# Will this change to a Trainium2 kernel pass its check?

The kernel runs 3 model parts in a row (pe, gru, lumina) on the 8 cores of one Trainium2 chip. It is written with Tile and Bass and kept as a source tree under src/, which a build step joins into one file. The check builds it, runs it in the instruction-level simulator with the race detector on, and compares the outputs with a reference. The source before the change passes.

## The change

~~~diff
--- a/src/gru/section.py
+++ b/src/gru/section.py
@@ -10,7 +10,7 @@
 BIASES = ((), (), (), (0, 1), (2, 3), (4,))
 def section(tc, a, t, k, ins, stream, tk):
     nc = tc.nc
-    s = Sems(tc, "g", own="ho yg yl yu lw fs dw fin", pe="pb pr pz pn pl pu dn fm bt yr", act="r z n da rl rp yc", dve="dv h t1 t2 zh on hb hm fy y st fi fo hr rs lf")
+    s = Sems(tc, "g", own="ho yg pl yu fs dw fin", pe="pb pr pz pn pu dn fm bt yr", act="r z n da rl rp yc", dve="dv h t1 t2 zh on hb hm fy y st fi fo hr rs lf lw yl")
     done = {}
     a.used.clear()
     with tc.tile_critical(name="gru", done=done):
@@ -71,11 +71,14 @@
         s.dn.up(mlp.spread_e(nc, a, t, stream, tk))
         s.dn.wait(nc.scalar, len(FREES) + 1)
         mlp.store_scale(nc, a, t, s)
+        s.fs.wait(nc.sync, 1)
+        for part in (1, 2):
+            tk["lw_o"] += l_load.w_o(nc, t, ins, stream, part)
         fold.second_half(nc, t, s, stream, tk, range(3, 6))
         s.bt.wait(nc.vector, 1)
         s.fs.up(fold.store(nc, a, t))
         mlp.finish_e(nc, a, t, s)
-        early = [(s.yg, ["y_g"]), (s.ho, ["hn_own"]), (s.yl, [0]), (s.yu, ["gyl", 1]), (s.lw, ["lwqkv"]), (s.fs, ["lbias", "lbv", "lwraw"]), (s.dw, ["w_down", "lw_oa"])]
+        early = [(s.yg, ["y_g"]), (s.ho, ["hn_own"]), (s.yu, ["gyl", 0, 1]), (s.fs, ["lwqkv", "lbias", "lbv", "lwraw"]), (s.dw, ["w_down"])]
         close(nc, a, s, done, "dve act pe pool", early)
 def loads(nc, t, s, ins, stream, tk):
     sp = nc.sync
--- a/src/lumina/load.py
+++ b/src/lumina/load.py
@@ -22,13 +22,14 @@
     k["lg"] += [stream.load(sp, t["lgp"][:, 64 * j : 64 * j + 64], ins[f"lumina_g_{x}n"][:].partition_broadcast(1)) for j, x in enumerate("qk")]
     k["lcs"] = [x for j, name in enumerate(("lumina_cos", "lumina_sin")) for x in rope.load(stream, sp, ins[name], t["lcs"], j, ((0, 2),))]
     return k
-def mlp_down(nc, t, ins, stream):
+def mlp_down(nc, t, ins, stream, half):
     w = ins["lumina_w_down"].rearrange("(r p m) n -> p r (m n)", r=8, m=4)
     out = t["lw_down"][:, :, :].rearrange("p (r m) n -> p r (m n)", r=8)
-    return {"lw_down": [stream.load(nc.sync, out[:, 4 * i : 4 * i + 4, :], w[:, 4 * i : 4 * i + 4, :]) for i in range(2)]}
+    four = slice(4 * half, 4 * half + 4)
+    return stream.load(nc.sync, out[:, four, :], w[:, four, :])
 def own_mod5(nc, t, every, pid):
     flat = every.rearrange("r o f -> (r o f)")[5 * c.D : 6 * c.D].unsqueeze(0)
-    nc.sync.dma_start(out=t["lm5row"][:, :], in_=flat[:, bass.ds(pid * 192, 192)])
+    nc.sync.dma_start(out=t["lm5row"][:, :], in_=flat[:, bass.ds(pid % 4 * 384, 384)])
 def gate_up(nc, t, ins, stream, i):
     name, m = ("gate", "up")[i % 2], i // 2
     w = ins["lumina_w_" + name].rearrange("(p c) n -> p c n", c=c.K)
@@ -36,8 +37,8 @@
 def w_o(nc, t, ins, stream, part):
     w = ins["lumina_w_o"].rearrange("(s d) n -> d s n", d=192)
     if part < 2:
-        return [stream.load(nc.sync, t["lw_oa"][:, i, :], w[0:128, i, :], max_dma_last_dim=SHORT) for i in range(4 * part, 4 * part + 4)]
-    return [stream.load((nc.sync, nc.gpsimd)[odd], t["lw_ob"][64 * odd : 64 * odd + 64, :, :], w[128:192, odd::2, :]) for odd in range(2)]
+        return [stream.load(nc.sync, t[f"lw_o{part}"][:, i, :], w[0:128, 4 * part + i, :], max_dma_last_dim=SHORT) for i in range(4)]
+    return [stream.load((nc.sync, nc.scalar)[odd], t["lw_ob"][64 * odd : 64 * odd + 64, :, :], w[128:192, odd::2, :]) for odd in range(2)]
 def rows(nc, t, every, stream):
     flat = every.rearrange("r o f -> (r o f)")[2 * c.D : 5 * c.D]
     return {"mod_rows": [stream.load(nc.sync, t["lmods"][:, 0:3, :], flat.rearrange("(j g f) -> g j f", j=3, g=4))]}
--- a/src/lumina/mlp.py
+++ b/src/lumina/mlp.py
@@ -3,15 +3,16 @@
 from src.lumina import config as c
 AF = mybir.ActivationFunctionType
 ALU = mybir.AluOpType
-PIECES = range(8)
+CHUNKS, STEPS = range(4), range(8)
+OUT, HALF = 384, 192
 def wires(tc):
     left = tc.alloc_semaphore("hid_left")
-    return [Wire(tc, f"hid{j}", left) for j in PIECES]
+    return [Wire(tc, f"hid{m}", left) for m in CHUNKS]
 def hidden(nc, a, t, s, stream, tk, k):
     if k == 0:
         for ticket in tk["lw_gu"]:
             stream.need(nc.tensor, ticket)
-    u, m = k // 4, k % 4
+    m, u = k // 2, k % 2
     s.sg.wait(nc.tensor, k - 1)
     s.hd.wait(nc.tensor, k - 1)
     for i, name in enumerate(("lw_gate", "lw_up")):
@@ -19,32 +20,33 @@
         for ch in range(c.K):
             last = nc.tensor.matmul(out, lhsT=t[name][:, ch, m::4], rhs=t["lh2_all"][:, :, ch, 16 * u : 16 * u + 16], start=ch == 0, stop=ch == c.K - 1)
         s.pg.up(last)
-def gate(t, k):
-    return t["lsg"][:, k % 4, 128 * (k // 4) : 128 * (k // 4) + 128]
 def silu(nc, a, t, s, k):
     s.pg.wait(nc.scalar, 2 * k + 1)
-    s.sg.up(nc.scalar.activation(gate(t, k), a.bank(2 * (k % 2), 128), AF.Silu))
+    s.sg.up(nc.scalar.activation(t["lsg"][:, k, :], a.bank(2 * (k % 2), 128), AF.Silu))
 def multiply(nc, a, t, s, k):
+    m, u = k // 2, k % 2
     s.sg.wait(nc.vector, k + 1)
     s.pg.wait(nc.vector, 2 * k + 2)
-    s.hd.up(nc.vector.tensor_tensor(out=t["lhid"][:, k, :], in0=a.bank(2 * (k % 2) + 1, 128), in1=gate(t, k), op=ALU.mult))
-def send(nc, t, s, wire, k):
-    s.hd.wait(nc.gpsimd, k + 1)
-    wire.put(nc, t["lhid_all"][:, k, :, :], t["lhid"][:, k, :], repeat="R p f -> S p R f")
-def down(nc, a, t, s, stream, tk, wire, k):
+    four = lambda x: x.unsqueeze(1).broadcast_to([128, 4, 128])
+    s.hd.up(nc.vector.tensor_tensor(out=t["lhid"][:, m, 4 * u : 4 * u + 4, :], in0=four(a.bank(2 * (k % 2) + 1, 128)), in1=four(t["lsg"][:, k, :]), op=ALU.mult))
+def send(nc, t, s, wire, m):
+    s.hd.wait(nc.gpsimd, 2 * m + 2)
+    wire.put(nc, t["lhid_all"][:, m, :, :], t["lhid"][:, m, :, :], rearrange="R p S f -> S p R f")
+def down(nc, a, t, s, stream, tk, wire, m):
     for ticket in tk["lw_down"]:
         stream.need(nc.tensor, ticket)
     wire.need(nc.tensor)
-    m = k % 4
-    for r in range(8):
-        last = nc.tensor.matmul(a.bank(4 + k // 4, 192), lhsT=t["lhid_all"][:, k, r, :], rhs=t["lw_down"][:, 4 * r + m, :], start=m + r == 0, stop=m + r == 10)
-    if m == 3:
-        s.pd.up(last)
-def finish(nc, a, t, s, u, x):
+    for h in range(2):
+        for r in range(8):
+            last = nc.tensor.matmul(a.bank(4 + h, HALF), lhsT=t["lhid_all"][:, m, r, :], rhs=t["lw_down"][:, 4 * r + m, HALF * h : HALF * h + HALF], start=m + r == 0, stop=m + r == 10)
+        if m == 3:
+            s.pd.up(last)
+def finish(nc, a, t, s, x):
     v = nc.vector
-    s.pd.wait(v, s.pd.count())
-    if u == 0:
-        x.need(v)
-    s.yt.wait(v, s.yt.up(v.tensor_tensor(out=t["lyt"][:, :], in0=a.bank(4 + u, 192), in1=t["lm5"][:, :], op=ALU.mult)))
-    s.y.up(v.tensor_tensor(out=t[f"ly{u}"][:, :], in0=t["lx_all"][:, u, :], in1=t["lyt"][:, :], op=ALU.add))
+    x.need(v)
+    for h in range(2):
+        cols = slice(HALF * h, HALF * h + HALF)
+        s.pd.wait(v, h + 1)
+        s.yt.wait(v, s.yt.up(v.tensor_tensor(out=t["lyt"][:, cols], in0=a.bank(4 + h, HALF), in1=t["lm5"][:, cols], op=ALU.mult)))
+        s.y.up(v.tensor_tensor(out=t["ly"][:, cols], in0=t["lx_all"][:, cols], in1=t["lyt"][:, cols], op=ALU.add))
 
--- a/src/lumina/mod.py
+++ b/src/lumina/mod.py
@@ -54,7 +54,7 @@
     s.mr.up(nc.scalar.copy(t[f"mod{2 + i}"][:, :], a.bank(5 + i, c.W)))
 def spread_own(nc, a, t, s):
     s.m1.wait(nc.tensor, 1)
-    s.mp.up(nc.tensor.matmul(a.bank(6, 192), lhsT=t["lone"][:, :], rhs=t["lm5row"][:, :], start=True, stop=True))
+    s.mp.up(nc.tensor.matmul(a.bank(6, c.W), lhsT=t["lone"][:, :], rhs=t["lm5row"][:, :], start=True, stop=True))
     s.mp.wait(nc.scalar, s.mp.count())
-    s.mr.up(nc.scalar.copy(t["lm5"][:, :], a.bank(6, 192)))
+    s.mr.up(nc.scalar.copy(t["lm5"][:, :], a.bank(6, c.W)))
 
--- a/src/lumina/out.py
+++ b/src/lumina/out.py
@@ -1,11 +1,11 @@
 from src.common.first import to_first
-from src.lumina import config as c
-HALF, COLS = c.D // 2, c.D // 8
-def send(tc, t, u, body):
-    out = t[f"lout{u}"]
-    to_first(tc, [(lambda rank: out[:, COLS * rank : COLS * rank + COLS], t[f"ly{u}"][:, :])], [out[:, :]], f"y2_{u}", body)
-def store(nc, t, out, u, here):
+from src.lumina.mlp import OUT
+def send(tc, t, body):
+    outs = t["lout0"], t["lout1"]
+    place = lambda rank: outs[rank // 4][:, OUT * (rank % 4) : OUT * (rank % 4) + OUT]
+    to_first(tc, [(place, t["ly"][:, :])], [x[:, :] for x in outs], "y2", body)
+def store(nc, t, out, here):
     rows = out.rearrange("(n p) d -> p n d", n=2)
-    nc.sync.dma_start(out=rows[:, u, 0:HALF], in_=t[f"lout{u}"][:, 0:HALF], cond=here[0])
-    nc.scalar.dma_start(out=rows[:, u, HALF:], in_=t[f"lout{u}"][:, HALF:], cond=here[1])
+    for u, queue in enumerate((nc.sync, nc.scalar)):
+        queue.dma_start(out=rows[:, u, :], in_=t[f"lout{u}"][:, :], cond=here[u])
 
--- a/src/lumina/plan.py
+++ b/src/lumina/plan.py
@@ -26,16 +26,21 @@
     "lwqkv": ("D", 31744, (128, 6, 576), BF),
 }
 PLAN = {
-    "lw_oa": ("A", 0, (128, 8, 1536), BF),
-    "lw_ob": ("A", 24576, (128, 4, 1536), BF),
+    "lw_o0": ("A", 0, (128, 4, 1536), BF),
+    "lw_o1": ("B", 27648, (128, 4, 1536), BF),
+    "lw_ob": ("B", 39936, (128, 4, 1536), BF),
     "lw_gate": ("B", 0, (128, 12, 512), BF),
     "lw_up": ("B", 12288, (128, 12, 512), BF),
-    "lw_down": ("A", 36864, (128, 32, 192), BF),
-    "lxs": ("A", 49152, (32, 8, 192), F32),
-    "lout1": ("A", 55296, (128, 1536), BF),
+    "lw_down": ("A", 36864, (128, 32, 384), BF),
+    "lout1": ("A", 61440, (128, 1536), BF),
     "lmods": ("C", 0, (4, 4, 384), F32),
     "lgroup": ("C", 6144, (4, 128), F32),
     "lone": ("C", 6656, (1, 128), F32),
+    "lm5row": ("C", 7168, (1, 384), F32),
+    "lrb": ("C", 8704, (128, 4, 32), BF),
+    "lperm": ("C", 8960, (128, 128), F32),
+    "lxs": ("C", 9472, (128, 384), F32),
+    "lyt": ("C", 11008, (128, 384), F32),
     "mod2": ("D", 4096, (128, 384), F32),
     "mod3": ("D", 5632, (128, 384), F32),
     "mod4": ("D", 7168, (128, 384), F32),
@@ -59,21 +64,17 @@
     "lnmT": ("A", 54432, (128, 256), BF),
     "lrc": ("A", 54944, (128, 3, 256), F32),
     "lsend": ("A", 58016, (128, 8, 2, 32), BF),
-    "lrecv": ("B", 43008, (128, 8, 2, 32), BF),
-    "lrb": ("A", 60064, (128, 4, 32), BF),
-    "lmodh": ("B", 27648, (128, 384), F32),
-    "lh2": ("B", 29184, (128, 384), BF),
-    "lh2_own": ("B", 29952, (128, 12, 32), BF),
-    "lh2_all": ("B", 30720, (128, 8, 12, 32), BF),
-    "lsg": ("B", 36864, (128, 4, 256), F32),
-    "lhid": ("B", 40960, (128, 8, 128), BF),
-    "lhid_all": ("B", 44032, (128, 8, 8, 128), BF),
+    "lrecv": ("B", 52224, (128, 8, 2, 32), BF),
+    "lh2_all": ("A", 12288, (128, 8, 12, 32), BF),
+    "lsg": ("A", 18432, (128, 8, 128), F32),
+    "lhid": ("A", 22528, (128, 4, 8, 128), BF),
+    "lmodh": ("A", 30720, (128, 384), F32),
+    "lh2": ("A", 32256, (128, 384), BF),
+    "lh2_own": ("A", 33024, (128, 12, 32), BF),
+    "lhid_all": ("B", 44032, (128, 4, 8, 128), BF),
     "lout0": ("B", 60416, (128, 1536), BF),
-    "ly0": ("B", 63488, (128, 192), BF),
-    "ly1": ("B", 63872, (128, 192), BF),
-    "lyt": ("B", 64256, (128, 192), F32),
-    "lx_all": ("B", 24576, (128, 2, 192), F32),
-    "lm5": ("B", 26112, (128, 192), F32),
-    "lm5row": ("B", 26880, (1, 192), F32),
+    "ly": ("B", 63488, (128, 384), BF),
+    "lx_all": ("B", 24576, (128, 384), F32),
+    "lm5": ("B", 26112, (128, 384), F32),
 }
 
--- a/src/lumina/proj.py
+++ b/src/lumina/proj.py
@@ -12,7 +12,7 @@
         if i == 8:
             s.rb.wait(nc.tensor, 1)
         left = t["lrecv"][:, i, 0, :] if i < 8 else t["lrb"][:, i - 8, :]
-        w = t["lw_oa"][:, i, :] if i < 8 else t["lw_ob"][:, i - 8, :]
+        w = t[("lw_o0", "lw_o1", "lw_ob")[i // 4]][:, i % 4, :]
         for g in range(4):
             last = nc.tensor.matmul(a.bank(0, c.W, rows=slice(32 * g, 32 * g + 32)), lhsT=left, rhs=w[:, c.W * g : c.W * g + c.W], start=i == 0, stop=i == 11, skip_group_check=True)
     s.pj.up(last)
@@ -24,9 +24,13 @@
     s.xt.wait(v, 1)
     s.xm.up(v.tensor_tensor(out=t["lxm"][:, :], in0=t["gyl"][:, :], in1=t["lt32"][:, :], op=ALU.add))
     s.xm.wait(v, 1)
-def unfold(nc, t, s):
-    s.xm.wait(nc.scalar, 1)
-    s.rp.wait(nc.scalar, 1)
-    for g in range(4):
-        s.xs.up(nc.scalar.copy(t["lxs"][:, 2 * g : 2 * g + 2, :].rearrange("p s f -> p (s f)"), t["lxm"][32 * g : 32 * g + 32, :]))
+def permutation(nc, t, k, s):
+    cut = lambda x, pattern: x.rearrange(pattern, g=4, t=2)
+    s.pr.up(nc.vector.tensor_copy(cut(t["lperm"][:, :], "p (t g i) -> p t g i"), cut(k.ident32[:, :], "p (g t i) -> p t g i")))
+def deal(nc, a, t, s):
+    s.pr.wait(nc.tensor, 1)
+    s.xm.wait(nc.tensor, 1)
+    s.px.up(nc.tensor.matmul(a.bank(7, c.W), lhsT=t["lperm"][:, :], rhs=t["lxm"][:, :], start=True, stop=True))
+    s.px.wait(nc.scalar, 1)
+    s.xs.up(nc.scalar.copy(t["lxs"][:, :], a.bank(7, c.W)))
 
--- a/src/lumina/sections.py
+++ b/src/lumina/sections.py
@@ -9,8 +9,6 @@
     a.used.clear()
     with tc.tile_critical(name="lumina_attention", done=done):
         tk |= load.rows(nc, t, every, stream)
-        for part in (1, 2):
-            tk["lw_o"] += load.w_o(nc, t, ins, stream, part)
         rows.need(nc.tensor)
         for j in range(3):
             qkv.project(nc, a, t, s, j)
@@ -60,15 +58,16 @@
         close(nc, a, s, done, "act pe", [(s.yp, ["gyp"])])
 def project(tc, a, t, k, ins, stream, tk, heads):
     nc = tc.nc
-    s = Sems(tc, "lo", own="ho xs fin", pe="pj fm mp", act="rl rp mr", dve="rb m4 xt xm st fi fo hs hr m1")
+    s = Sems(tc, "lo", own="ho xs fin", pe="pj fm mp px", act="rl rp mr", dve="rb m4 xt xm st fi fo hs hr m1 pr")
     done = {}
     a.used.clear()
     with tc.tile_critical(name="lumina_projection", done=done):
         heads.need(nc.vector, nc.tensor)
         heads.need(nc.sync)
-        tk |= load.mlp_down(nc, t, ins, stream)
+        tk["lw_down"] = [load.mlp_down(nc, t, ins, stream, 0)]
         proj.pair_up(nc, t, s)
         s.m1.up(nc.vector.memset(t["lone"][:, :], 1.0))
+        proj.permutation(nc, t, k, s)
         proj.project(nc, a, t, s, stream, tk)
         proj.add(nc, a, t, s, stream, tk)
         ln.stats(nc, t, s, t["lxm"][:, :])
@@ -77,36 +76,26 @@
         ln.rstd(nc, t, k, s)
         ln.normalize_second(nc, t, s)
         ln.turn(nc, s, t["lh2_own"][:, :, :], t["lh2"][:, :])
-        proj.unfold(nc, t, s)
+        proj.deal(nc, a, t, s)
         mod.spread_own(nc, a, t, s)
-        warm(nc, a, t, 8)
+        warm(nc, a, t, 8, 5)
         close(nc, a, s, done, "dve pe act", [(s.ho, ["lh2_own"]), (s.xs, ["lxs"])])
-def first_tile(tc, a, t, k, stream, tk, rows, pieces, x):
+def last(tc, a, t, k, ins, stream, tk, rows, chunks, x):
     nc = tc.nc
     s = Sems(tc, "lm", own="hd y fin", pe="pg pd", act="sg", dve="yt")
     done = {}
     a.used.clear()
-    with tc.tile_critical(name="lumina_mlp_0", done=done):
-        rows.need(nc.tensor)
-        for i in range(8):
+    with tc.tile_critical(name="lumina_mlp", done=done):
+        rows.need(nc.tensor, nc.sync)
+        tk["lw_down"].append(load.mlp_down(nc, t, ins, stream, 1))
+        for i in mlp.STEPS:
             mlp.hidden(nc, a, t, s, stream, tk, i)
             mlp.silu(nc, a, t, s, i)
             mlp.multiply(nc, a, t, s, i)
-        for j in mlp.PIECES:
-            mlp.send(nc, t, s, pieces[j], j)
-        for j in range(4):
-            mlp.down(nc, a, t, s, stream, tk, pieces[j], j)
-        mlp.finish(nc, a, t, s, 0, x)
-        done[(pieces[0].left, sum(wire.n for wire in pieces))] = []
-        close(nc, a, s, done, "dve act pe", [(s.y, ["ly0"])])
-def second_tile(tc, a, t, k, stream, tk, pieces, x):
-    nc = tc.nc
-    s = Sems(tc, "ln", own="y fin", pe="pd", dve="yt")
-    done = {}
-    a.used.clear()
-    with tc.tile_critical(name="lumina_mlp_1", done=done):
-        for j in range(4, 8):
-            mlp.down(nc, a, t, s, stream, tk, pieces[j], j)
-        mlp.finish(nc, a, t, s, 1, x)
-        close(nc, a, s, done, "dve pe", [(s.y, ["ly1"])])
+        for m in mlp.CHUNKS:
+            mlp.send(nc, t, s, chunks[m], m)
+            mlp.down(nc, a, t, s, stream, tk, chunks[m], m)
+        mlp.finish(nc, a, t, s, x)
+        done[(chunks[0].left, sum(wire.n for wire in chunks))] = []
+        close(nc, a, s, done, "dve act pe", [(s.y, ["ly"])])
 
--- a/src/main.py
+++ b/src/main.py
@@ -1,9 +1,9 @@
 from src.schedule import run
 MESH = ("core_a", "core_b", "hbm")
 def input_shard_spec():
-    cols = {n: (None, MESH) for n in ("pe_w_q", "pe_w_k", "pe_w_v", "lumina_w_mod", "lumina_w_q", "lumina_w_k", "lumina_w_v", "lumina_w_gate", "lumina_w_up", "lumina_w_down")}
+    cols = {n: (None, MESH) for n in ("pe_w_q", "pe_w_k", "pe_w_v", "lumina_w_mod", "lumina_w_q", "lumina_w_k", "lumina_w_v", "lumina_w_gate", "lumina_w_up")}
     vecs = {n: (MESH,) for n in ("pe_b_q", "pe_b_k", "pe_b_v", "lumina_b_mod")}
-    return cols | vecs | {"gru_h0": (MESH, None)}
+    return cols | vecs | {"gru_h0": (MESH, None), "lumina_w_down": (None, MESH[1:])}
 def tile_stack_pe_gru_lumina_kernel(tc, ins, outs):
     run(tc, ins, outs)
 
--- a/src/schedule.py
+++ b/src/schedule.py
@@ -32,7 +32,7 @@
     tc.no_sync_barrier()
     stream = Stream(tc)
     rows, heads, rows2, x = (exchange.Wire(tc, n) for n in ("rows", "heads", "rows2", "x"))
-    pieces = mlp.wires(tc)
+    chunks = mlp.wires(tc)
     def before_mix():
         tk = front.section(tc, a, t, k, ins, stream)
         tc.no_sync_barrier()
@@ -70,14 +70,12 @@
     to_first(tc, gru_out.sends(t, y1), [y1[:, :]], "y1")
     tc.no_sync_barrier()
     sections.project(tc, a, t, k, ins, stream, tk, heads)
-    nc.sync.dma_start(out=outs[1][:, :], in_=y1[:, :], cond=pid == 0, max_dma_last_dim=2048)
     tc.no_sync_barrier()
     rows2.send(tc, (t["lh2_all"][:, :, :, :], t["lh2_own"][:, :, :]), repeat="R p q i -> S p R q i")
-    x.send(tc, *((t["lx_all"][:, u, :], t["lxs"][16 * u : 16 * u + 16, :, :]) for u in range(2)), rearrange="R j S f -> S (R j) f")
+    x.send(tc, (t["lx_all"][:, :], t["lxs"][:, :]), rearrange="R (S i) f -> S (R i) f")
     tc.no_sync_barrier()
-    l_out.send(tc, t, 0, lambda: sections.first_tile(tc, a, t, k, stream, tk, rows2, pieces, x))
+    l_out.send(tc, t, lambda: sections.last(tc, a, t, k, ins, stream, tk, rows2, chunks, x))
     tc.no_sync_barrier()
-    l_out.send(tc, t, 1, lambda: sections.second_tile(tc, a, t, k, stream, tk, pieces, x))
-    for u in range(2):
-        l_out.store(nc, t, outs[2], u, (pid == 0, pid_act == 0))
+    nc.sync.dma_start(out=outs[1][:, :], in_=y1[:, :], cond=pid == 0, max_dma_last_dim=2048)
+    l_out.store(nc, t, outs[2], (pid == 0, pid_act == 0))
 
~~~

## Review

The diff moves a number of tiles in src/lumina/plan.py: lw_ob and lw_o1 go to B, lhid and lh2_all to A, lyt and lxs to C. Which tiles share those bytes in the unchanged plan, and which arena and group does each entry belong to?

~~~text
$ cat -n src/lumina/plan.py | sed -n '1,80p'
1	from src.common.arena import BF, F32, I32
2	EARLY = {
3	    "w_mod": ("A", 0, (128, 12, 1152), BF),
4	    "modv": ("D", 14336, (65, 384), F32),
5	    "bmod": ("D", 64512, (65, 384), BF),
6	    "lvrow": ("D", 18688, (12, 128), BF),
7	    "condb": ("D", 18944, (128, 12), BF),
8	    "lwraw": ("C", 0, (128, 3, 12, 192), BF),
9	    "lgrow": ("C", 13824, (3, 128), BF),
10	    "lcs": ("C", 14080, (128, 2, 2, 32), BF),
11	    "lcsdup": ("C", 14336, (128, 2, 2, 128), BF),
12	    "modrow": ("D", 42112, (4, 768), F32),
13	    "cosL": ("C", 15872, (128, 256), BF),
14	    "sinL": ("D", 18944, (128, 256), BF),
15	    "scaleT": ("D", 15392, (128, 12), F32),
16	    "modb": ("D", 15680, (128, 12), BF),
17	    "lbias": ("D", 3904, (128, 16), F32),
18	    "lgv": ("D", 3968, (128, 4), F32),
19	    "lraw": ("D", 4000, (128, 12), F32),
20	    "lmv": ("D", 4064, (128, 4), F32),
21	    "lbv": ("D", 64512, (1, 192), BF),
22	    "lgp": ("D", 64256, (1, 128), BF),
23	    "lgs": ("D", 3008, (1, 4), BF),
24	    "lsb": ("D", 2944, (128, 4), F32),
25	    "lflag": ("D", 2976, (1, 1), I32),
26	    "lwqkv": ("D", 31744, (128, 6, 576), BF),
27	}
28	PLAN = {
29	    "lw_oa": ("A", 0, (128, 8, 1536), BF),
30	    "lw_ob": ("A", 24576, (128, 4, 1536), BF),
31	    "lw_gate": ("B", 0, (128, 12, 512), BF),
32	    "lw_up": ("B", 12288, (128, 12, 512), BF),
33	    "lw_down": ("A", 36864, (128, 32, 192), BF),
34	    "lxs": ("A", 49152, (32, 8, 192), F32),
35	    "lout1": ("A", 55296, (128, 1536), BF),
36	    "lmods": ("C", 0, (4, 4, 384), F32),
37	    "lgroup": ("C", 6144, (4, 128), F32),
38	    "lone": ("C", 6656, (1, 128), F32),
39	    "mod2": ("D", 4096, (128, 384), F32),
40	    "mod3": ("D", 5632, (128, 384), F32),
41	    "mod4": ("D", 7168, (128, 384), F32),
42	    "lt32": ("D", 10240, (128, 384), F32),
43	    "lxm": ("D", 11776, (128, 384), F32),
44	    "lh1": ("D", 15872, (128, 192), BF),
45	    "hn_own": ("D", 27520, (128, 6, 32), BF),
46	    "hn_all": ("D", 22528, (128, 8, 6, 32), BF),
47	    "hn2": ("A", 37248, (128, 6, 256), BF),
48	    "lqg": ("A", 40320, (128, 3, 256), BF),
49	    "lsq": ("A", 41856, (128, 3, 256), BF),
50	    "lq0": ("A", 43392, (128, 3, 256), BF),
51	    "lrs": ("A", 44928, (128, 3, 256), BF),
52	    "ltmp": ("A", 46464, (128, 3, 256), BF),
53	    "lrope": ("A", 48000, (128, 3, 256), BF),
54	    "lk2": ("A", 49536, (64, 256), BF),
55	    "lV": ("A", 50048, (128, 2, 320), BF),
56	    "lP": ("A", 51328, (128, 3, 2, 256), BF),
57	    "lln": ("A", 60416, (128, 768), F32),
58	    "lnmx": ("A", 54400, (128, 4), BF),
59	    "lnmT": ("A", 54432, (128, 256), BF),
60	    "lrc": ("A", 54944, (128, 3, 256), F32),
61	    "lsend": ("A", 58016, (128, 8, 2, 32), BF),
62	    "lrecv": ("B", 43008, (128, 8, 2, 32), BF),
63	    "lrb": ("A", 60064, (128, 4, 32), BF),
64	    "lmodh": ("B", 27648, (128, 384), F32),
65	    "lh2": ("B", 29184, (128, 384), BF),
66	    "lh2_own": ("B", 29952, (128, 12, 32), BF),
67	    "lh2_all": ("B", 30720, (128, 8, 12, 32), BF),
68	    "lsg": ("B", 36864, (128, 4, 256), F32),
69	    "lhid": ("B", 40960, (128, 8, 128), BF),
70	    "lhid_all": ("B", 44032, (128, 8, 8, 128), BF),
71	    "lout0": ("B", 60416, (128, 1536), BF),
72	    "ly0": ("B", 63488, (128, 192), BF),
73	    "ly1": ("B", 63872, (128, 192), BF),
74	    "lyt": ("B", 64256, (128, 192), F32),
75	    "lx_all": ("B", 24576, (128, 2, 192), F32),
76	    "lm5": ("B", 26112, (128, 192), F32),
77	    "lm5row": ("B", 26880, (1, 192), F32),
78	}
~~~

Several lumina tiles now start in A, B and C where the old plan held others: lw_o1 and lw_ob lie in B from 27648, lm5row, lrb, lperm, lxs and lyt lie under lwraw in C. The diff's GRU hunk loads w_o parts 1 and 2 into that part of B, behind s.fs on nc.sync except for the odd half of lw_ob, which goes on nc.scalar. What raises fs, and what stands on nc.sync after that wait?

~~~text
$ cat -n src/gru/section.py | sed -n '1,80p'
1	from src.common.sems import Sems, close
2	from src.gru import config as c
3	from src.gru import drive, load, out, recur
4	from src.lumina import fold, ln
5	from src.lumina import load as l_load
6	from src.pe import mlp
7	FREES = (5,)
8	FIRST_HALVES = ((), (), (0,), (1, 2), (3, 4), (5,))
9	SECOND_HALVES = ((), (), (), (0,), (1,), (2,))
10	BIASES = ((), (), (), (0, 1), (2, 3), (4,))
11	def section(tc, a, t, k, ins, stream, tk):
12	    nc = tc.nc
13	    s = Sems(tc, "g", own="ho yg yl yu lw fs dw fin", pe="pb pr pz pn pl pu dn fm bt yr", act="r z n da rl rp yc", dve="dv h t1 t2 zh on hb hm fy y st fi fo hr rs lf")
14	    done = {}
15	    a.used.clear()
16	    with tc.tile_critical(name="gru", done=done):
17	        e = iter(range(mlp.M))
18	        for b in range(6):
19	            drive.all_rows(nc, a, t, s, stream, tk, b)
20	        for step in range(c.STEPS):
21	            for gate in (0, 2, 1):
22	                if step == 0:
23	                    drive.share(nc, a, t, s, stream, tk, 0, gate)
24	                recur.state_share(nc, a, t, s, stream, tk, step, gate)
25	            if step + 1 < c.STEPS:
26	                drive.share(nc, a, t, s, stream, tk, step + 1, 0)
27	                down_e(nc, a, t, s, e, 1)
28	                for gate in (2, 1):
29	                    drive.share(nc, a, t, s, stream, tk, step + 1, gate)
30	            if step == 0:
31	                mlp.turn_back(nc, a, t, k, s)
32	            else:
33	                down_e(nc, a, t, s, e, 2)
34	            bias = fold.biases(nc, a, t, stream, tk, BIASES[step])
35	        s.bt.up(bias)
36	        out.last(nc, a, t, s, stream, tk)
37	        nc.scalar.preload_act_table_set("sigmoid_and_others")
38	        for b in (1, 3, 5):
39	            drive.store_all(nc, a, t, s, b)
40	        for step in range(c.STEPS):
41	            recur.gates(nc, a, t, s, step)
42	            if step == 0:
43	                mlp.store_rows(nc, a, t, s, 0)
44	            fold.first_half(nc, t, s, stream, tk, FIRST_HALVES[step])
45	        nc.scalar.preload_act_table_set("natural_log_exp_and_others")
46	        drive.first_state(nc, t, s, stream, tk)
47	        for b in (0, 2, 4):
48	            drive.store_all(nc, a, t, s, b)
49	        for step in range(c.STEPS):
50	            recur.products(nc, a, t, s, step)
51	            recur.next_state(nc, t, s, step)
52	            if step == 0:
53	                mlp.store_rows(nc, a, t, s, 1)
54	                loads(nc, t, s, ins, stream, tk)
55	            if step == 4:
56	                out.residual(nc, t, s, stream, tk)
57	            fold.second_half(nc, t, s, stream, tk, SECOND_HALVES[step])
58	        out.add_last(nc, a, t, s)
59	        s.yl.wait(nc.vector, 1)
60	        ln.stats(nc, t, s, t["gy4"][:, :])
61	        down_e(nc, a, t, s, e, 3)
62	        ln.mix(nc, a, t, k, s, 2)
63	        down_e(nc, a, t, s, e, 6)
64	        ln.unmix(nc, a, t, s, 2)
65	        ln.rstd(nc, t, k, s)
66	        ln.normalize(nc, t, s, t["lh1"][:, :], t["gy4"][:, :])
67	        ln.turn(nc, s, t["hn_own"][:, :, :], t["lh1"][:, :])
68	        out.unfold(nc, a, t, s)
69	        out.store_unfolded(nc, a, t, s)
70	        s.dw.up(down_e(nc, a, t, s, e, mlp.M))
71	        s.dn.up(mlp.spread_e(nc, a, t, stream, tk))
72	        s.dn.wait(nc.scalar, len(FREES) + 1)
73	        mlp.store_scale(nc, a, t, s)
74	        fold.second_half(nc, t, s, stream, tk, range(3, 6))
75	        s.bt.wait(nc.vector, 1)
76	        s.fs.up(fold.store(nc, a, t))
77	        mlp.finish_e(nc, a, t, s)
78	        early = [(s.yg, ["y_g"]), (s.ho, ["hn_own"]), (s.yl, [0]), (s.yu, ["gyl", 1]), (s.lw, ["lwqkv"]), (s.fs, ["lbias", "lbv", "lwraw"]), (s.dw, ["w_down", "lw_oa"])]
79	        close(nc, a, s, done, "dve act pe pool", early)
80	def loads(nc, t, s, ins, stream, tk):
~~~

The lines raise s.fs once, at 76 after fold.store, but stop at the head of loads (80), so what stands on nc.sync is not shown. The diff rewrites early at 78, whose entries are tile names and integers. What do names and integers mean in a.used and close, and how does the arena place banks?

~~~text
$ cat -n src/common/arena.py | sed -n '1,70p'
1	from concourse import mybir
2	BF = mybir.dt.bfloat16
3	F32 = mybir.dt.float32
4	I32 = mybir.dt.int32
5	SIZE = {BF: 2, F32: 4, I32: 4}
6	REGIONS = {"A": (0, 65536), "B": (65536, 65536), "C": (131072, 16384), "D": (147456, 65344)}
7	TOTAL = 212800
8	BANK = 512
9	class Tensors(dict):
10	    def __init__(self, used):
11	        super().__init__()
12	        self.used = used
13	    def __getitem__(self, name):
14	        self.used.add(name)
15	        return super().__getitem__(name)
16	class Arena:
17	    def __init__(self, nc):
18	        self.nc = nc
19	        base = -(-nc.sbuf_base // 32) * 32
20	        self.slab = nc.alloc_sbuf_tensor("arena_slab", [128, TOTAL], mybir.dt.uint8)
21	        self.base = base
22	        self.pairs = [nc.alloc_psum_tensor(f"banks{2 * i}{2 * i + 1}", [128, 2 * BANK], F32) for i in range(4)]
23	        self.used = set()
24	        self.t = Tensors(self.used)
25	    def place(self, plan):
26	        for name, (region, offset, shape, dtype) in plan.items():
27	            start, room = REGIONS[region]
28	            size = SIZE[dtype]
29	            for n in shape[1:]:
30	                size *= n
31	            assert offset % 32 == 0 and offset + size <= room, (name, offset, size, room)
32	            assert name not in self.t, name
33	            self.t[name] = self.nc.alloc_sbuf_tensor_at(name, list(shape), dtype, offset=self.base + start + offset)
34	        return self.t
35	    def bank(self, i, cols=BANK, rows=slice(0, 128), at=0):
36	        start = BANK * (i % 2) + at
37	        assert start + cols <= 2 * BANK
38	        self.used.add(i // 2)
39	        return self.pairs[i // 2][rows, start : start + cols]
40	    def bank_bf(self, i, cols=2 * BANK, rows=slice(0, 128), at=0):
41	        return self.bank(i, cols // 2, rows, at // 2).bitcast(BF)
42	    def whole(self, *names):
43	        out = []
44	        for n in names:
45	            x = self.pairs[n] if isinstance(n, int) else dict.__getitem__(self.t, n)
46	            out.append(x[tuple(slice(None) for _ in x.shape)])
47	        return out
48	    def touched(self, *but):
49	        names = [n for n in self.used if n not in but]
50	        return self.whole(*sorted(names, key=str))
~~~

The early list of section.py 78 goes to close, and the diff renames counters: pl moves from pe to own, yl and lw from own to dve, and fs gains a wait on nc.sync. Where in src/ are fs, yl, yu, lw, pl, pu and bt raised and waited, and on which engines?

~~~text
$ grep -rnE 's\.(fs|yl|yu|lw|pl|pu|bt|yg)\b|def (close|up|wait|own|count|need|warm|section|loads)\b|own_mod5|warm\(' src
src/pe/mlp.py:8:def up(nc, a, t, s, stream, tk, m):
src/pe/mlp.py:48:    s.yg.up(eng.tensor_copy(out, ps) if half else eng.copy(out, ps))
src/pe/front.py:20:def section(tc, a, t, k, ins, stream):
src/pe/front.py:36:                warm(nc, a, t, i, 7)
src/pe/attention.py:84:    warm(nc, a, t, 7)
src/pe/attention.py:88:    warm(nc, a, t, 6)
src/pe/mlp_section.py:8:def section(tc, a, t, k, ins, stream, tk, every):
src/pe/back.py:6:def section(tc, a, t, k, ins, stream, tk):
src/pe/back.py:25:        warm(nc, a, t, 4, 0)
src/pe/qkv.py:18:def count(turns, engine, ops, m):
src/gru/section.py:11:def section(tc, a, t, k, ins, stream, tk):
src/gru/section.py:35:        s.bt.up(bias)
src/gru/section.py:59:        s.yl.wait(nc.vector, 1)
src/gru/section.py:75:        s.bt.wait(nc.vector, 1)
src/gru/section.py:76:        s.fs.up(fold.store(nc, a, t))
src/gru/section.py:78:        early = [(s.yg, ["y_g"]), (s.ho, ["hn_own"]), (s.yl, [0]), (s.yu, ["gyl", 1]), (s.lw, ["lwqkv"]), (s.fs, ["lbias", "lbv", "lwraw"]), (s.dw, ["w_down", "lw_oa"])]
src/gru/section.py:80:def loads(nc, t, s, ins, stream, tk):
src/gru/section.py:85:    s.yg.wait(sp, 2)
src/gru/out.py:31:    s.pl.up(last)
src/gru/out.py:33:    s.yl.wait(nc.tensor, 1)
src/gru/out.py:36:    s.pu.up(last)
src/gru/out.py:42:    s.pu.wait(nc.scalar, 1)
src/gru/out.py:43:    s.yu.up(nc.scalar.copy(t["gyl"][:, :], a.bank(3, 2 * c.W)))
src/gru/out.py:50:    s.pl.wait(nc.vector, 1)
src/gru/out.py:52:    s.yl.up(nc.vector.tensor_tensor(out=t["gy4"][:, :], in0=a.bank(0, c.W), in1=t["gx4"][:, :], op=ALU.add))
src/schedule.py:63:    l_load.own_mod5(nc, t, every, pid)
src/common/warm.py:1:def warm(nc, a, t, n, bank=7, times=4):
src/common/stream.py:20:    def need(self, engine, ticket):
src/common/exchange.py:29:    def need(self, *engines):
src/common/sems.py:10:    def count(self):
src/common/sems.py:12:    def up(self, inst, by=1):
src/common/sems.py:16:    def wait(self, engine, value):
src/common/sems.py:37:def close(nc, a, s, done, engines, early=(), dram=(), most=None, late=()):
src/lumina/sections.py:59:        warm(nc, a, t, 6, 5)
src/lumina/sections.py:82:        warm(nc, a, t, 8)
src/lumina/fold.py:41:        s.lw.up(v.scalar_tensor_tensor(folded(t, q), t["lwraw"][:, :, c.K1 + q, :], t["scaleT"][:, c.K1 + q : c.K1 + q + 1], folded(t, q), ALU.mult, ALU.add))
src/lumina/load.py:29:def own_mod5(nc, t, every, pid):
~~~

Integers are PSUM bank pairs and names whole tiles. fs, yl and lw are each raised by vector lines, section.py 76, out.py 52 and fold.py 41. The diff puts yl and lw among vector's counters and makes nc.sync wait for fs; how does src/common/sems.py treat own against a group, and what does close do with early?

~~~text
$ cat -n src/common/sems.py | sed -n '1,75p'
1	ENGINES = {"pe": "tensor", "act": "scalar", "dve": "vector", "pool": "gpsimd"}
2	class Sem:
3	    def __init__(self, tc, name):
4	        self.sem = tc.alloc_semaphore(name)
5	        self.n = self.base = 0
6	        self.seen = {}
7	    def rebase(self):
8	        self.base = self.n
9	        return self
10	    def count(self):
11	        return self.n - self.base
12	    def up(self, inst, by=1):
13	        inst.then_inc(self.sem, by)
14	        self.n += by
15	        return self.count()
16	    def wait(self, engine, value):
17	        key = str(engine.engine)
18	        value += self.base
19	        if value > self.base and value > self.seen.get(key, 0):
20	            engine.wait_ge(self.sem, value)
21	            self.seen[key] = value
22	class Sems:
23	    banks = {}
24	    @classmethod
25	    def start(cls):
26	        cls.banks.clear()
27	    def __init__(self, tc, section, own="", **by_engine):
28	        for name in own.split():
29	            setattr(self, name, Sem(tc, f"{section}_{name}"))
30	        for engine, names in by_engine.items():
31	            bank = self.banks.setdefault(engine, [])
32	            for i, name in enumerate(names.split()):
33	                if i == len(bank):
34	                    bank.append(Sem(tc, f"{engine}_{i}"))
35	                assert not hasattr(self, name), name
36	                setattr(self, name, bank[i].rebase())
37	def close(nc, a, s, done, engines, early=(), dram=(), most=None, late=()):
38	    named = [n for _, names in early for n in names]
39	    for sem, names in early:
40	        done[(sem.sem, sem.n)] = a.whole(*names)
41	    if most:
42	        done[(most.sem, most.n)] = a.touched(*named, *late)
43	    for e in engines.split():
44	        s.fin.up(getattr(nc, ENGINES[e]).drain(fusable=True))
45	    done[(s.fin.sem, s.fin.n)] = (a.whole(*late) if most else a.touched(*named)) + list(dram)
~~~

Each name in an engine's group takes the semaphore at its position in that engine's list, rebased, and early frees names at a counter's last value. The new w_o hunk puts the odd lw_ob half on nc.scalar, while s.fs is waited on nc.sync alone. Which tiles in src/gru, with their offsets, lie in A, B and C beside lw_o1, lw_ob, lw_o0 and the C tiles?

~~~text
$ grep -rnE '"[ABC]", ?[0-9]+, ?\(' src/gru
src/gru/plan.py:3:    "w_in": ("B", 0, (128, 6, 2304), BF),
src/gru/plan.py:4:    "w_back": ("B", 27648, (128, 6, 2304), BF),
src/gru/plan.py:5:    "gw_o": ("B", 55296, (128, 6, 768), BF),
~~~

In src/gru, w_back fills B 27648 to 55296 (6*2304*2 bytes), so lw_o1 and lw_ob lie wholly under it; PE matmuls likely read it in the recurrence. Region A has no GRU entry, so which PE tiles, w_down among them, lie in A, B and C, and which lines read w_back?

~~~text
$ grep -rnE '"[ABC]", ?[0-9]+, ?\(|"w_back"|"w_down"|"lw_o|"lm5row"|"lone"|s\.dn\b|s\.bt\b|l_load\.|load\.w_o' src
src/pe/mlp.py:28:        stream.need(nc.tensor, tk["w_down"][m // 4])
src/pe/mlp.py:29:        last = nc.tensor.matmul(out, lhsT=t["w_down"][:, m, 128 * ch : 128 * ch + 128], rhs=t["hid"][:, m, 0:96], start=m == 0, stop=m == M - 1, skip_group_check=True)
src/pe/mlp.py:30:    s.dn.up(last)
src/pe/mlp.py:35:    s.dn.wait(nc.vector, i + 1)
src/pe/mlp.py:51:        last = nc.tensor.matmul(a.bank(6, rows=slice(64 * n, 64 * n + 64)), lhsT=t["hid"][:, i, 96:160], rhs=t["w_down"][:, i, 512 * n : 512 * n + 512], start=i == 0, stop=False, skip_group_check=True)
src/pe/front.py:98:        tk.update(l_load.cond(nc, t, ins, stream))
src/pe/front.py:106:        tk.update(l_load.modulation(nc, t, ins, stream))
src/pe/front.py:115:        tk["w_mod"].append(l_load.w_mod(nc, t, ins, stream, 2))
src/pe/front.py:117:        tk["w_down"] = load.down(nc, t, ins, stream, range(6, 8))
src/pe/plan.py:3:    "x": ("A", 0, (128, 10, 1024), BF),
src/pe/plan.py:4:    "hT": ("A", 20480, (128, 8, 1280), BF),
src/pe/plan.py:5:    "wraw": ("A", 40960, (128, 3, 8, 128), BF),
src/pe/plan.py:6:    "wqkv": ("A", 47104, (128, 3, 8, 128), BF),
src/pe/plan.py:7:    "hrow0": ("A", 53248, (128, 1024), BF),
src/pe/plan.py:8:    "hrow1": ("A", 55296, (128, 1024), BF),
src/pe/plan.py:10:    "qk0": ("A", 57344, (128, 2, 1280), BF),
src/pe/plan.py:11:    "csrow": ("A", 62464, (128, 2, 10, 32), BF),
src/pe/plan.py:12:    "w_down": ("A", 0, (128, 32, 1024), BF),
src/pe/plan.py:13:    "w_up0": ("B", 0, (128, 8, 2048), BF),
src/pe/plan.py:14:    "w_up1": ("B", 32768, (128, 8, 2048), BF),
src/pe/plan.py:15:    "w_o": ("C", 0, (128, 8, 1024), BF),
src/pe/mlp_section.py:21:        tk |= l_load.projections(nc, t, ins, stream)
src/pe/back.py:49:        tk["w_down"] = load.down(nc, t, ins, stream, range(6)) + tk["w_down"]
src/pe/back.py:51:        tk |= l_load.gains(nc, t, ins, stream)
src/pe/load.py:38:    return [stream.load(nc.sync, t["w_down"][:, 4 * m : 4 * m + 4, :], w[:, 4 * m : 4 * m + 4, :]) for m in parts]
src/gru/recur.py:14:                stream.need(pe, tk["w_back"][q // 2])
src/gru/recur.py:18:            last = pe.matmul(out, lhsT=state[:, q, :], rhs=t["w_back"][:, q, at + c.W * g : at + c.W * g + c.W],
src/gru/section.py:35:        s.bt.up(bias)
src/gru/section.py:71:        s.dn.up(mlp.spread_e(nc, a, t, stream, tk))
src/gru/section.py:72:        s.dn.wait(nc.scalar, len(FREES) + 1)
src/gru/section.py:75:        s.bt.wait(nc.vector, 1)
src/gru/section.py:78:        early = [(s.yg, ["y_g"]), (s.ho, ["hn_own"]), (s.yl, [0]), (s.yu, ["gyl", 1]), (s.lw, ["lwqkv"]), (s.fs, ["lbias", "lbv", "lwraw"]), (s.dw, ["w_down", "lw_oa"])]
src/gru/section.py:82:    tk["lw_o"] = []
src/gru/section.py:84:    tk["lw_gu"] = [l_load.gate_up(nc, t, ins, stream, 0)]
src/gru/section.py:88:    tk["lw_gu"] += [l_load.gate_up(nc, t, ins, stream, i) for i in (1, 2)]
src/gru/section.py:89:    s.dn.wait(sp, 1)
src/gru/section.py:90:    tk["lw_o"] += l_load.w_o(nc, t, ins, stream, 0)
src/gru/section.py:91:    tk["lw_gu"].append(l_load.gate_up(nc, t, ins, stream, 3))
src/gru/section.py:97:            s.dn.up(last)
src/gru/plan.py:3:    "w_in": ("B", 0, (128, 6, 2304), BF),
(99 lines in all)
~~~

w_down fills A 0 to 65536, w_back is read at recur.py 18, and dn is raised at section.py 71 and 97, though the 99-line list was cut at 40. The diff gives warm in lumina_projection bank 5 instead of the default 7. What does warm read and write, and does it mark a tile as used?

~~~text
$ cat -n src/common/warm.py | sed -n '1,20p'
1	def warm(nc, a, t, n, bank=7, times=4):
2	    ones = t["ones"][:, :].unsqueeze(1).broadcast_to([128, times, 128])
3	    for _ in range(n):
4	        nc.tensor.matmul(a.bank(bank, 128 * times).rearrange("p (n c) -> p n c", n=times), lhsT=t["ones"][:, :], rhs=ones, start=True, stop=True)
~~~

warm reads ones and writes 512 columns of the given bank with no wait, marking that pair as used. So in lumina_projection its bank 5, and deal's bank 7 from the diff, must be free of a pending read. Which banks do ln.mix, ln.unmix and others in src/lumina use, and which engine does fold.store run on?

~~~text
$ grep -rnE 'ln\.(un)?mix\(|def (un)?mix|a\.bank\((bank|b\b|[2-7i]|at)|a\.bank_bf|def store|def second_half|v = |eng|return nc|return v' src/lumina
src/lumina/proj.py:20:    v = nc.vector
src/lumina/sections.py:75:        ln.mix(nc, a, t, k, s, 2)
src/lumina/sections.py:76:        ln.unmix(nc, a, t, s, 2)
src/lumina/tables.py:13:            last = rope.transpose(nc, t["lcsdup"], j, n, 2, n, k.ident, a.bank(2, 256, at=256 * j))
src/lumina/tables.py:15:def store(nc, a, t, s):
src/lumina/tables.py:19:        last = nc.vector.tensor_copy(dst, a.bank(2, 256, at=256 * j).rearrange("p (m s i) -> p s m i", m=2, s=8))
src/lumina/mlp.py:18:        out = a.bank(2 * (k % 2) + i, 128).rearrange("p (s i) -> p s i", s=8)
src/lumina/mlp.py:26:    s.sg.up(nc.scalar.activation(gate(t, k), a.bank(2 * (k % 2), 128), AF.Silu))
src/lumina/mlp.py:30:    s.hd.up(nc.vector.tensor_tensor(out=t["lhid"][:, k, :], in0=a.bank(2 * (k % 2) + 1, 128), in1=gate(t, k), op=ALU.mult))
src/lumina/mlp.py:40:        last = nc.tensor.matmul(a.bank(4 + k // 4, 192), lhsT=t["lhid_all"][:, k, r, :], rhs=t["lw_down"][:, 4 * r + m, :], start=m + r == 0, stop=m + r == 10)
src/lumina/mlp.py:44:    v = nc.vector
src/lumina/mlp.py:48:    s.yt.wait(v, s.yt.up(v.tensor_tensor(out=t["lyt"][:, :], in0=a.bank(4 + u, 192), in1=t["lm5"][:, :], op=ALU.mult)))
src/lumina/bound.py:8:    v = nc.vector
src/lumina/bound.py:19:def store(nc, a, t, s):
src/lumina/attention_true_max.py:7:    return nc.values_load(t["lflag"][0:1, 0:1], min_val=0, max_val=1)
src/lumina/attention_true_max.py:19:        row = a.bank_bf(1, 128, rows=slice(0, 1))
src/lumina/attention_true_max.py:23:        ps = a.bank(2, 256)
src/lumina/attention_true_max.py:29:        v = (0, 64, 192)[h]
src/lumina/attention_true_max.py:30:        nc.tensor.matmul(a.bank(bank, 256, at=at), lhsT=t["lV"][:, u, v : v + 128], rhs=t["lP"][:, h, u, :], start=u == 0, stop=u == 1)
src/lumina/attention_true_max.py:32:    nc.vector.reciprocal(rc, a.bank(bank, 256, rows=sums, at=at))
src/lumina/attention_true_max.py:34:    attend.weigh(nc, t["lsend"][out, :, slot, :], cut(a.bank(bank, 256, rows=out, at=at)), cut(rc))
src/lumina/mod.py:9:    s.qt.up(nc.tensor.transpose(a.bank_bf(6, 12), t["lvrow"][:, :], k.ident[0:12, 0:12]))
src/lumina/mod.py:12:    s.qs.up(nc.scalar.activation(t["condb"][:, :], a.bank_bf(6, 12), AF.Silu))
src/lumina/mod.py:17:            last = nc.tensor.matmul(a.bank(7, c.W, rows=slice(32 * n, 32 * n + 1)), lhsT=t["condb"][:, ch : ch + 1], rhs=t["w_mod"][:, ch, c.W * n : c.W * n + c.W], start=ch == 0, stop=False)
src/lumina/mod.py:22:        last = nc.tensor.matmul(a.bank(7, c.W, rows=row), lhsT=t["ones"][row, 0:1], rhs=t["bmod"][row, :], start=False, stop=True)
src/lumina/mod.py:24:def store(nc, a, t, s):
src/lumina/mod.py:28:        s.mv.up(nc.scalar.copy(t["modv"][row, :], a.bank(7, c.W, rows=row)))
src/lumina/mod.py:42:def store_columns(nc, a, t, s):
src/lumina/mod.py:51:    s.mp.up(nc.tensor.matmul(a.bank(5 + i, c.W), lhsT=t["lgroup"][:, :], rhs=t["lmods"][:, i, :], start=True, stop=True))
src/lumina/mod.py:52:def store_rows(nc, a, t, s, i):
src/lumina/mod.py:54:    s.mr.up(nc.scalar.copy(t[f"mod{2 + i}"][:, :], a.bank(5 + i, c.W)))
src/lumina/mod.py:57:    s.mp.up(nc.tensor.matmul(a.bank(6, 192), lhsT=t["lone"][:, :], rhs=t["lm5row"][:, :], start=True, stop=True))
src/lumina/mod.py:59:    s.mr.up(nc.scalar.copy(t["lm5"][:, :], a.bank(6, 192)))
src/lumina/fold.py:9:    s.gt.up(nc.tensor.transpose(a.bank_bf(0, 4, at=160)[:, 0:3], t["lgrow"][:, :], k.ident[0:3, 0:3]))
src/lumina/fold.py:18:            last = nc.tensor.matmul(a.bank(4, 1, rows=slice(p, p + m), at=100 + col), lhsT=weight(t, ch, at, m), rhs=t["modb"][:, ch : ch + 1], start=ch == 0, stop=ch == c.K - 1, skip_group_check=True)
src/lumina/fold.py:20:        last = nc.tensor.matmul(a.bank(4, 192, rows=slice(0, 1), at=256), lhsT=t["modb"][:, ch : ch + 1], rhs=weight(t, ch, 384, 192), start=ch == 0, stop=ch == c.K - 1, skip_group_check=True)
src/lumina/fold.py:22:def store_gains(nc, a, t, s):
src/lumina/fold.py:24:    nc.vector.tensor_copy(t["lgv"][:, 0:3], a.bank_bf(0, 4, at=160)[:, 0:3])
src/lumina/fold.py:25:def store(nc, a, t):
src/lumina/fold.py:26:    nc.vector.tensor_copy(t["lbias"][:, 0:3], a.bank(4, 3, at=100))
(62 lines in all)
~~~

fold.store begins with a vector copy of bank 4 at fold.py 26; ln.mix in lumina_projection uses 2, spread_own 6, mod.py 51 uses 5 to 7. fold's later lines were cut. Next, the diff calls wire.put with rearrange and stream.load on nc.scalar: which keywords and counters do Wire and Stream hold, per queue or shared?

~~~text
$ grep -rnE 'class |def (put|send|need|load|__init__)|rearrange|repeat|left|queue|ticket|remote|alloc_semaphore|then_inc|wait_ge|self\.(free|n |n\+|n=|sems|slots|next|pool)|dma_start|return' src/common
src/common/first.py:9:    return rank, CoreAddress.from_physical(there), get_dma_mask_from_physical(logical_to_physical_core_id(core, 0), there)
src/common/first.py:17:                cc.remote_dma(place(rank), source, remote_sem=cc.sems[0], pid=first.pnc, routing_id=first.rid, dma_engine_mask=mask)
src/common/norm.py:4:    return nc.vector.scalar_tensor_tensor(mv[:, 1:2], mv[:, 0:1], mv[:, 0:1], mv[:, 1:2], ALU.mult, ALU.add)
src/common/norm.py:6:    return nc.tensor.matmul(ps, lhsT=mix, rhs=mv, start=True, stop=True)
src/common/norm.py:8:    return nc.vector.scalar_tensor_tensor(mv[:, 1:2], mv[:, 0:1], mv[:, 0:1], mv[:, 1:2], ALU.mult, ALU.subtract)
src/common/norm.py:15:    return nc.gpsimd.tensor_tensor(out=out, in0=out, in1=mhalf, op=ALU.pow)
src/common/norm.py:17:    return nc.vector.tensor_scalar(out, x, mean, r, ALU.subtract, ALU.mult)
src/common/warm.py:4:        nc.tensor.matmul(a.bank(bank, 128 * times).rearrange("p (n c) -> p n c", n=times), lhsT=t["ones"][:, :], rhs=ones, start=True, stop=True)
src/common/arena.py:9:class Tensors(dict):
src/common/arena.py:10:    def __init__(self, used):
src/common/arena.py:15:        return super().__getitem__(name)
src/common/arena.py:16:class Arena:
src/common/arena.py:17:    def __init__(self, nc):
src/common/arena.py:34:        return self.t
src/common/arena.py:39:        return self.pairs[i // 2][rows, start : start + cols]
src/common/arena.py:41:        return self.bank(i, cols // 2, rows, at // 2).bitcast(BF)
src/common/arena.py:47:        return out
src/common/arena.py:50:        return self.whole(*sorted(names, key=str))
src/common/stream.py:2:class Stream:
src/common/stream.py:3:    def __init__(self, tc):
src/common/stream.py:7:    def load(self, queue, out, in_, **how):
src/common/stream.py:8:        key = str(queue.engine)
src/common/stream.py:12:            self.rings[key] = [0, [self.tc.alloc_semaphore(f"load_{name}_{i}") for i in range(depth)]]
src/common/stream.py:16:            queue.wait_ge(sem, 16 * turn)
src/common/stream.py:17:        queue.dma_start(out=out, in_=in_, **how).then_inc(sem, 16)
src/common/stream.py:19:        return sem, 16 * (turn + 1)
src/common/stream.py:20:    def need(self, engine, ticket):
src/common/stream.py:21:        sem, value = ticket
src/common/stream.py:24:            engine.wait_ge(sem, value)
src/common/consts.py:14:class Consts:
src/common/consts.py:15:    def __init__(self, tc, arena):
src/common/consts.py:27:            return self.t["cst"][:, MATS.index(name), :]
src/common/consts.py:29:            return self.t["gmix"][:, FOLDS.index(name), :]
src/common/consts.py:30:        return self.t[{"eps6": "eps"}.get(name, name)]
src/common/consts.py:42:            v.tensor_reduce(out=mix[:, 0:w], in_=i32[:, :].rearrange("p (j m) -> p m j", j=n), axis=AX.X, op=ALU.add)
src/common/rope.py:1:def load(stream, queue, source, csrow, j, blocks):
src/common/rope.py:2:    tickets, tile = [], 0
src/common/rope.py:4:        src = source[at : at + 128 * w, :].rearrange("(p n) d -> p n d", n=w)
src/common/rope.py:5:        tickets.append(stream.load(queue, csrow[:, j, tile : tile + w, :], src))
src/common/rope.py:7:    return tickets
(79 lines in all)
~~~

stream.py keeps a ring of semaphores per queue (8 to 19), so a load on nc.scalar has its own counters; the Wire lines were cut off. The diff calls wire.put with a rearrange pattern of four axes and uses rows.need on two engines. What does src/common/exchange.py accept, and what arrival count and left count result?

~~~text
$ cat -n src/common/exchange.py | sed -n '1,60p'
1	ALL = [list(range(8))]
2	def nothing():
3	    return None
4	def scatter(tc, pairs, pattern="R p S f -> S p R f", body=nothing):
5	    with tc.collective(replica_groups=ALL, shared_outs=[r for r, _ in pairs], sems=len(pairs)) as cc:
6	        made = body()
7	        for (recv, send), sem in zip(pairs, cc.sems):
8	            n = cc.remote_dma_broadcast_einops(recv, send, remote_sem=sem, rearrange=pattern)
9	            cc.wait_inc(sem, n, acquire=[recv])
10	    return made
11	def gather(tc, recv, send, pattern="R p f -> S p R f", hold=False, body=nothing):
12	    with tc.collective(replica_groups=ALL, shared_outs=[recv], sems=1) as cc:
13	        body()
14	        n = cc.remote_dma_broadcast_einops(recv, send, remote_sem=cc.sems[0], repeat=pattern)
15	        return cc.wait_inc(cc.sems[0], n, acquire=[recv], block_collective=hold)
16	class Wire:
17	    def __init__(self, tc, name, left=None):
18	        self.name, self.n = name, 0
19	        self.came, self.left = tc.alloc_semaphore(f"{name}_came"), left or tc.alloc_semaphore(f"{name}_left")
20	    def put(self, nc, recv, send, **pattern):
21	        nc.gpsimd.remote_dma_broadcast_einops(recv, send, remote_sem=self.came, local_sem=self.left, **pattern)
22	        self.n += 16
23	    def send(self, tc, *pairs, **pattern):
24	        done = {}
25	        with tc.tile_critical(name=f"send_{self.name}", done=done):
26	            for recv, send in pairs:
27	                self.put(tc.nc, recv, send, **pattern)
28	            done[(self.left, self.n)] = list({x.tensor.name: x.tensor.ap() for pair in pairs for x in pair}.values())
29	    def need(self, *engines):
30	        for engine in engines:
31	            engine.wait_ge(self.came, self.n)
~~~

A put adds 16 to the wire's count n, up to which need waits on came, whatever its pattern, left is shared through its argument, and need takes several engines, so the new keywords fit. Two diff points stay open: lw moves to vector's group with lwqkv freed at fs, and y1's store moves behind l_out.send, just ahead of l_out.store. Which engine raises lw, and where do y1, own_mod5, pid and ident32 stand?

~~~text
$ grep -rnE 'folded\(|"lwqkv"|y1\b|own_mod5|pid\b|ident32|def second_half|v = .*gpsimd|^    v = nc.vector$|sections\.(attention|project|prepare)|gru.*section\(' src
src/pe/mlp.py:63:    v = nc.vector
src/pe/front.py:11:        K3 x2 V2a x3 V2b k1 k2 s0 Q1a V3a s1 s2 w0 Q1b k3 s3 w1 V3b y1 q1 s4 w2 V4 w3 s5 w4 s6 w5 Q2a s7 s8 w6 Q2b
src/pe/front.py:16:         Y0 X1 x2 k0 x3 X2 q0 X3 Z0 k1 k2 k3 y1 q1 Y1 Z1 d0 y2 Y2 Z2 q2 d1 d2 d3 d4"""
src/pe/ln_m.py:87:        last = nc.tensor.transpose(a.bank(6 + half, 96, at=96 * ch), x, k.ident32[0:96, 0:96])
src/pe/ln_m.py:90:    v = nc.vector
src/pe/attention.py:81:    v = nc.vector
src/pe/attention.py:87:    s.fl.up(nc.tensor.matmul(a.bank(0, 128, rows=slice(0, 1)), lhsT=t["fm"][:, 5:6], rhs=k.ident32[:, :], start=True, stop=True))
src/pe/attention.py:90:    v = nc.vector
src/pe/load.py:18:    pid = nc.gpsimd.partition_id()
src/pe/load.py:21:        nc.gpsimd.dma_start(out=t["xo_g"][16 * s : 16 * s + 16, :], in_=g[s, bass.ds(pid * 16, 16), :])
src/pe/load.py:23:        nc.gpsimd.dma_start(out=t["xo_e"][64 * n : 64 * n + 64, :], in_=ins["pe_x"][bass.ds(pid * 64, 64), 512 * n : 512 * n + 512])
src/gru/recur.py:31:    v = nc.vector
src/gru/recur.py:44:    v = nc.vector
src/gru/section.py:69:        out.store_unfolded(nc, a, t, s)
src/gru/section.py:78:        early = [(s.yg, ["y_g"]), (s.ho, ["hn_own"]), (s.yl, [0]), (s.yu, ["gyl", 1]), (s.lw, ["lwqkv"]), (s.fs, ["lbias", "lbv", "lwraw"]), (s.dw, ["w_down", "lw_oa"])]
src/gru/out.py:41:def store_unfolded(nc, a, t, s):
src/gru/out.py:45:    v = nc.vector
src/schedule.py:40:        pid = nc.sync.partition_id()
src/schedule.py:43:        return tk, (pid, nc.scalar.partition_id(), nc.gpsimd.partition_id())
src/schedule.py:44:    tk, (pid, pid_act, pid_pool) = exchange.scatter(tc, [(t["recv"][:, :, :], t["send"][:, :, :])], body=before_mix)
src/schedule.py:49:    (y0_g, y0_e), y1 = pe_out.buffers(nc), gru_out.buffer(nc)
src/schedule.py:52:    gru_section.section(tc, a, t, k, ins, stream, tk)
src/schedule.py:62:    pe_out.store(nc.sync, y0_e, outs[0], pid == 0)
src/schedule.py:63:    l_load.own_mod5(nc, t, every, pid)
src/schedule.py:70:    to_first(tc, gru_out.sends(t, y1), [y1[:, :]], "y1")
src/schedule.py:72:    sections.project(tc, a, t, k, ins, stream, tk, heads)
src/schedule.py:73:    nc.sync.dma_start(out=outs[1][:, :], in_=y1[:, :], cond=pid == 0, max_dma_last_dim=2048)
src/schedule.py:82:        l_out.store(nc, t, outs[2], u, (pid == 0, pid_act == 0))
src/common/first.py:17:                cc.remote_dma(place(rank), source, remote_sem=cc.sems[0], pid=first.pnc, routing_id=first.rid, dma_engine_mask=mask)
src/common/consts.py:9:    "ident32": ("D", 1280, (128, 128), F32),
src/common/consts.py:19:        i32 = t["ident32"]
src/common/consts.py:32:        i32 = self.ident32
src/common/consts.py:39:        i32, v = self.ident32, nc.vector
src/lumina/proj.py:20:    v = nc.vector
src/lumina/sections.py:37:        s.gr.up(nc.vector.tensor_copy(t["lgroup"][:, :].rearrange("k (g m) -> k g m", g=4), k.ident32[0:4, 0:4].unsqueeze(2).broadcast_to([4, 4, 32])))
src/lumina/sections.py:111:        close(nc, a, s, done, "dve pe", [(s.y, ["ly1"])])
src/lumina/mlp.py:44:    v = nc.vector
src/lumina/bound.py:8:    v = nc.vector
src/lumina/plan.py:26:    "lwqkv": ("D", 31744, (128, 6, 576), BF),
src/lumina/plan.py:73:    "ly1": ("B", 63872, (128, 192), BF),
(53 lines in all)
~~~

y1 comes from gru_out.buffer(nc) (schedule.py 49), own_mod5 follows the GRU section (52, 63), and ident32 is a 128 by 128 F32 tile (consts.py 9). That list was cut, so the engine behind v at fold.py 41 was not shown and stays open, as does Stream's depth for nc.scalar (stream.py 9 to 11). Does the changed kernel pass the check?

## Verdict

1. The change moves w_o parts 1 and 2 into the GRU section, gives each core one token tile and 384 columns, and relocates tiles.
2. lw_o1 and lw_ob cover B 27648 to 52224, under w_back (27648 to 55296), read at recur.py 18. The old loads came after the section. Now nc.sync waits for fs (76), raised after vector's bt wait (75); bt follows the recurrence matmuls (20 to 35). The nc.scalar half lacks fs but follows dn 2 (71, 72), later on the tensor queue. Closed.
3. The fs wait precedes its increment in program order. fold.store begins with a vector copy (fold.py 26), and no sync load was seen that it awaits; likely no cycle.
4. lhid_all (B 44032 to 52224) covers the part of lw_ob from 44032 on: a sender needs rows2 from all cores, hence finished projections. lrecv starts at 52224. Half 1 of lw_down waits for rows2 on nc.sync.
5. In lumina_projection warm writes bank 5; ln.mix takes 2 (sections.py 75), spread_own 6, deal 7. Closed on these lines.
6. A put adds 16 whatever its pattern (exchange.py 20 to 22); four chunks share left.
7. The permutation deals (t g i) rows, matching rank // 4 and rank % 4.
8. Open: the engine raising lw, Stream's depth for nc.scalar, pid % 4 and an integer rank in to_first. The risk that weighs most is step 2, and it is covered; the open ones likely hold.

Forecast: passes.

## The check

~~~text
tile_stack_pe_gru_lumina.py: 49 modules, 2274 lines
Relative error of output 0 in the simulator: 3.136e-03
Relative error of output 1 in the simulator: 4.228e-03
Relative error of output 2 in the simulator: 4.836e-03
1 passed
~~~

## What the pass rests on

The changed kernel passed with relative errors of 3.136e-03, 4.228e-03 and 4.836e-03; which orders mattered, that output does not show. The w_o loads into w_back's bytes, behind s.fs on nc.sync and dn on nc.scalar, weigh most. What does nc.sync already wait for in loads?

~~~text
$ cat -n src/gru/section.py | sed -n '66,110p'
66	        ln.normalize(nc, t, s, t["lh1"][:, :], t["gy4"][:, :])
67	        ln.turn(nc, s, t["hn_own"][:, :, :], t["lh1"][:, :])
68	        out.unfold(nc, a, t, s)
69	        out.store_unfolded(nc, a, t, s)
70	        s.dw.up(down_e(nc, a, t, s, e, mlp.M))
71	        s.dn.up(mlp.spread_e(nc, a, t, stream, tk))
72	        s.dn.wait(nc.scalar, len(FREES) + 1)
73	        mlp.store_scale(nc, a, t, s)
74	        s.fs.wait(nc.sync, 1)
75	        for part in (1, 2):
76	            tk["lw_o"] += l_load.w_o(nc, t, ins, stream, part)
77	        fold.second_half(nc, t, s, stream, tk, range(3, 6))
78	        s.bt.wait(nc.vector, 1)
79	        s.fs.up(fold.store(nc, a, t))
80	        mlp.finish_e(nc, a, t, s)
81	        early = [(s.yg, ["y_g"]), (s.ho, ["hn_own"]), (s.yu, ["gyl", 0, 1]), (s.fs, ["lwqkv", "lbias", "lbv", "lwraw"]), (s.dw, ["w_down"])]
82	        close(nc, a, s, done, "dve act pe pool", early)
83	def loads(nc, t, s, ins, stream, tk):
84	    sp = nc.sync
85	    tk["lw_o"] = []
86	    s.hm.wait(sp, 4)
87	    tk["lw_gu"] = [l_load.gate_up(nc, t, ins, stream, 0)]
88	    s.yg.wait(sp, 2)
89	    tk["gx4"] = load.last_rows(nc, t, stream)
90	    s.hm.wait(sp, 6)
91	    tk["lw_gu"] += [l_load.gate_up(nc, t, ins, stream, i) for i in (1, 2)]
92	    s.dn.wait(sp, 1)
93	    tk["lw_o"] += l_load.w_o(nc, t, ins, stream, 0)
94	    tk["lw_gu"].append(l_load.gate_up(nc, t, ins, stream, 3))
95	def down_e(nc, a, t, s, steps, n):
96	    last = None
97	    for _, i in zip(range(n), steps):
98	        last = mlp.down_e(nc, a, t, i)
99	        if i in FREES:
100	            s.dn.up(last)
101	    return last
~~~

nc.sync already waits for hm 6 and dn 1 before part 0 (90, 92). Warm's bank 5, apart from deal's bank 7, is the other candidate from the diff. Does the race detector in lib cover PSUM?

~~~text
$ grep -rnE 'RaceCondition|race_detect|detect_race|vector clock|happens.before' lib/concourse
(library or docs, not printed)
~~~

The candidate break puts warm back in bank 7 of lumina_projection, where deal's result awaits a scalar copy. Which lines in src/lumina raise and wait for px, xs and mr, and does the tensor engine wait for that copy anywhere before warm?

~~~text
$ grep -rnE 's\.(px|xs|mr|pr|mp|m1)\b|warm\(|proj\.deal|spread_own|ln\.turn' src/lumina
src/lumina/proj.py:29:    s.pr.up(nc.vector.tensor_copy(cut(t["lperm"][:, :], "p (t g i) -> p t g i"), cut(k.ident32[:, :], "p (g t i) -> p t g i")))
src/lumina/proj.py:31:    s.pr.wait(nc.tensor, 1)
src/lumina/proj.py:33:    s.px.up(nc.tensor.matmul(a.bank(7, c.W), lhsT=t["lperm"][:, :], rhs=t["lxm"][:, :], start=True, stop=True))
src/lumina/proj.py:34:    s.px.wait(nc.scalar, 1)
src/lumina/proj.py:35:    s.xs.up(nc.scalar.copy(t["lxs"][:, :], a.bank(7, c.W)))
src/lumina/sections.py:57:        warm(nc, a, t, 6, 5)
src/lumina/sections.py:69:        s.m1.up(nc.vector.memset(t["lone"][:, :], 1.0))
src/lumina/sections.py:78:        ln.turn(nc, s, t["lh2_own"][:, :, :], t["lh2"][:, :])
src/lumina/sections.py:79:        proj.deal(nc, a, t, s)
src/lumina/sections.py:80:        mod.spread_own(nc, a, t, s)
src/lumina/sections.py:81:        warm(nc, a, t, 8, 5)
src/lumina/sections.py:82:        close(nc, a, s, done, "dve pe act", [(s.ho, ["lh2_own"]), (s.xs, ["lxs"])])
src/lumina/mod.py:51:    s.mp.up(nc.tensor.matmul(a.bank(5 + i, c.W), lhsT=t["lgroup"][:, :], rhs=t["lmods"][:, i, :], start=True, stop=True))
src/lumina/mod.py:53:    s.mp.wait(nc.scalar, i + 1)
src/lumina/mod.py:54:    s.mr.up(nc.scalar.copy(t[f"mod{2 + i}"][:, :], a.bank(5 + i, c.W)))
src/lumina/mod.py:55:def spread_own(nc, a, t, s):
src/lumina/mod.py:56:    s.m1.wait(nc.tensor, 1)
src/lumina/mod.py:57:    s.mp.up(nc.tensor.matmul(a.bank(6, c.W), lhsT=t["lone"][:, :], rhs=t["lm5row"][:, :], start=True, stop=True))
src/lumina/mod.py:58:    s.mp.wait(nc.scalar, s.mp.count())
src/lumina/mod.py:59:    s.mr.up(nc.scalar.copy(t["lm5"][:, :], a.bank(6, c.W)))
~~~

proj.py 35 has the scalar copy of bank 7; every printed tensor wait after proj.py 33 (m1 at mod.py 56) precedes warm without waiting for that copy. The other grep listed race classes at lib/concourse/race_detector.pyi lines 41 to 54, one of them for PSUM banks. What does that class cover?

~~~text
$ cat -n lib/concourse/race_detector.pyi | sed -n '1,70p'
(library or docs, not printed)
~~~

Among its cases the class has two engines that use one PSUM bank within the same quadrant of 32 partitions, unordered, whether or not they share bytes. sections.py 81 therefore decides a hazard: warm is kept in bank 5, away from the copy out of bank 7. With the default bank 7 restored on that line, does the check report a race?

The bank argument 5 at sections.py 81 keeps warm away from bank 7, where proj.deal puts the permuted rows (proj.py 33) and the scalar engine copies them to lxs (35). Between that matmul and warm, the printed tensor wait is m1 (mod.py 56), which says nothing of the copy. Without the argument warm defaults to bank 7 (warm.py 1), and its 512 columns overwrite the rows while the scalar copy may still be reading. Nothing seen orders the two, so the race detector should stop the run.

~~~diff
--- a/src/lumina/sections.py
+++ b/src/lumina/sections.py
@@ -78,7 +78,7 @@
         ln.turn(nc, s, t["lh2_own"][:, :, :], t["lh2"][:, :])
         proj.deal(nc, a, t, s)
         mod.spread_own(nc, a, t, s)
-        warm(nc, a, t, 8, 5)
+        warm(nc, a, t, 8)
         close(nc, a, s, done, "dve pe act", [(s.ho, ["lh2_own"]), (s.xs, ["lxs"])])
 def last(tc, a, t, k, ins, stream, tk, rows, chunks, x):
     nc = tc.nc
~~~

Data race: the race detector likely stops the run with RaceCondition or PsumBankConflict between a warm matmul on the tensor engine and the scalar copy of bank 7 into lxs in lumina_projection.

~~~text
tile_stack_pe_gru_lumina.py: 49 modules, 2274 lines
E   concourse.bass_interp.WorkerRaceCondition: Worker process crashed during simulation: 3 (exit code 1), 4 (exit code 1), 5 (exit code 1), 6 (exit code 1), 7 (exit code 1), 8 (exit code 1)
E   Worker 3 raised bass_rust.PsumBankConflict: PSUM bank conflict (core 2): PE WRITE(banks67) and the earlier Activation READ(banks67) both use PSUM bank 7, partitions 0-31, and nothing orders them: the earlier instruction is Activation instruction #172 and engine PE is only synchronized with Activation instructions through #169. Two engines may not access one 2048-byte PSUM bank within the same 32-partition quadrant at the same time, reads included and whether or not their bytes overlap (here partitions 0-127 on Activation and 0-127 on PE): the bank is one single-ported RAM per partition and the hardware does not arbitrate. On trn2 the NEFF runs to completion and NRT reports TRAINIUM_NC_ERROR_TYPE_PSUM_COLLISION (NRT_EXEC_COMPLETED_WITH_ERR, code 1004), a colliding read can return corrupted data and a colliding Activation or DVE write is mostly dropped; measured for every pairing of a PE write, an Activation read or write and a DVE read or write in one block, clean across quadrants and across banks. Order the two with a semaphore wait, or put them on different banks. (neuron-cc's s
E   Prior Instruction I-5177 : ACT TensorCopy wait:S[le_fin]>=2 out=[dt.float32@timed_kernel/lxs_232_set:[[384, 128], [1, 384]]] in=[dt.float32@banks67_set+512:[[1024, 128], [1, 384]]]  update:S[lo_xs]++1 layer=timed_kernel
E   Current Instruction I-5182 :  PE Matmult out=[dt.float32@banks67_set+512:[[1024, 128], [1, 512]]] in=[dt.bfloat16@timed_kernel/ones_160_set:[[128, 128], [0, 4], [1, 128]], dt.bfloat16@timed_kernel/ones_160_set:[[128, 128], [1, 128]]] start_tensor_calc=True stop_tensor_calc=True tile_size=(128, 128) tile_position=(0, 0)  layer=timed_kernel
E   Prior READ AP: PhysicalAccessPattern(ap=[[1024, 128], [1, 384]], offset=512, dtype=dt.float32, dynamic_ap_info=None, memref='banks67', memsetref='banks67_set', shape_register=None, bass_ap=None)
E   Current WRITE AP: PhysicalAccessPattern(ap=[[1024, 128], [1, 512]], offset=512, dtype=dt.float32, dynamic_ap_info=None, memref='banks67', memsetref='banks67_set', shape_register=None, bass_ap=None)
E   Prior Instruction Traceback:
E     File "test_sim_stack_pe_gru_lumina.py", line 1161, in test_tile_stack_pe_gru_lumina
E       _rtest()
E     File "test_sim_stack_pe_gru_lumina.py", line 867, in test_tile_stack_pe_gru_lumina
E       _ret = tile_stack_pe_gru_lumina_kernel(tc, ins, outs)
E     File "src/main.py:8, in tile_stack_pe_gru_lumina_kernel
E       schedule__run(tc, ins, outs)
E     File "src/schedule.py:72, in schedule__run
E       lumina_sections__project(tc, a, t, k, ins, stream, tk, heads)
E     File "src/lumina/sections.py:79, in lumina_sections__project
E       lumina_proj__deal(nc, a, t, s)
E     File "src/lumina/proj.py:35, in lumina_proj__deal
E       s.xs.up(nc.scalar.copy(t["lxs"][:, :], a.bank(7, lumina_config__W)))
E   Current Instruction Traceback:
E     File "test_sim_stack_pe_gru_lumina.py", line 1161, in test_tile_stack_pe_gru_lumina
E       _rtest()
E     File "test_sim_stack_pe_gru_lumina.py", line 867, in test_tile_stack_pe_gru_lumina
E       _ret = tile_stack_pe_gru_lumina_kernel(tc, ins, outs)
E     File "src/main.py:8, in tile_stack_pe_gru_lumina_kernel
E       schedule__run(tc, ins, outs)
E     File "src/schedule.py:72, in schedule__run
E       lumina_sections__project(tc, a, t, k, ins, stream, tk, heads)
E     File "src/lumina/sections.py:81, in lumina_sections__project
E       common_warm__warm(nc, a, t, 8)
E     File "src/common/warm.py:4, in common_warm__warm
E       nc.tensor.matmul(a.bank(bank, 128 * times).rearrange("p (n c) -> p n c", n=times), lhsT=t["ones"][:, :], rhs=ones, start=True, stop=True)
E   (The other workers' errors are in this exception's `raised`, and on stderr.)
1 failed
~~~

## Why

In lumina_projection, proj.deal has the tensor engine write the permuted rows to PSUM bank 7 (proj.py 33), and the scalar engine copies them to lxs (proj.py 35). The change moves warm from its default bank 7 to bank 5 (sections.py 81), and that version passed. With bank 7 restored and nothing else altered, worker 3 raised PsumBankConflict: the warm write and the earlier scalar read both used bank 7, and the tensor engine was synchronized with scalar instructions only through #169, while the copy was #172. The runs do not isolate the s.fs wait on nc.sync, the dn wait on nc.scalar or the moved tiles.

In these runs, warm in lumina_projection held in a bank apart from those that the scalar engine copied out, and failed in the bank of such a copy with nothing ordering the two.

Read before the verdict: src/lumina/plan.py:1-80, src/gru/section.py:1-80, src/common/arena.py:1-70, src/common/sems.py:1-75, src/common/warm.py:1-20, src/common/exchange.py:1-60.
